# Will this change to a Trainium2 kernel pass its check?

The kernel runs 4 model parts in a row (aimv2, gmlpb, mamba370, rnnt) on the 8 cores of one Trainium2 chip. It is written with Tile and Bass and kept as a source tree under src/, which a build step joins into one file. The check builds it, runs it in the instruction-level simulator with the race detector on, and compares the outputs with a reference. The source before the change passes.

## The change

~~~diff
--- a/src/common/stream.py
+++ b/src/common/stream.py
@@ -1,17 +1,24 @@
 from src.common.arena import RING, SLOT, SLOTS
 from src.common.lanes import Lane
 from src.common.section import finished
+PIECE, WINDOW = 256 * 1024, 3
+def pieces(out, src):
+    if len(out.shape) != 3 or out.shape[0] != 128:
+        return [(out, src)]
+    n = out.shape[1]
+    step = max(1, PIECE // (2 * 128 * out.shape[2]))
+    return [(out[:, i:min(i + step, n), :], src[:, i:min(i + step, n), :]) for i in range(0, n, step)]
 class Stream:
     def __init__(self, k, loads, slots):
         self.k, self.loads, self.next = k, loads, 0
         self.lane = [Lane(k.tc, f"slot{s}") for s in range(SLOTS + 1)]
         self.slot = {load[0]: s for load, s in zip(loads, slots, strict=True)}
         self.holder, self.freed = {}, set()
-        self.credit, self.arrival = {}, {}
+        self.credit, self.arrival, self.going = {}, {}, []
         k.lanes += self.lane
         k.loose |= set(self.lane)
     def restart(self):
-        self.credit, self.arrival = {}, {}
+        self.credit, self.arrival, self.going = {}, {}, []
     def take(self, engine):
         name, shape, _ = self.loads[self.next]
         s = self.slot[name]
@@ -27,8 +34,12 @@
         while upto not in self.holder.values() or self.holder[self.slot[upto]] != upto:
             name, _, parts = self.loads[self.next]
             t, lane = self.take(k.nc.sync), self.lane[self.slot[name]]
-            for where, src in parts(k):
-                lane.dma(k.nc.sync.dma_start(out=t[where], in_=src))
+            for where, whole in parts(k):
+                for out, src in pieces(t[where], whole):
+                    if len(self.going) >= WINDOW:
+                        before, count = self.going[-WINDOW]
+                        before.hold(k.nc.sync, count)
+                    self.going.append((lane, lane.dma(k.nc.sync.dma_start(out=out, in_=src))))
             self.arrival[name] = lane.n
             finished(k, name, (lane, lane.n))
     def ready(self, engine, *names):
--- a/src/schedule.py
+++ b/src/schedule.py
@@ -11,14 +11,14 @@
 from src.rnnt.last import last
 from src.rnnt import loads as rnnt_loads
 LOADS = [*gmlpb_loads.POSITION, *aimv2_loads.FIRST, *mamba_loads.W_IN, *aimv2_loads.DOWN[0],
-         *gmlpb_loads.W_IN, gmlpb_loads.W_OUT[0], aimv2_loads.DOWN[1][0], gmlpb_loads.W_OUT[1], aimv2_loads.DOWN[1][1], mamba_loads.W_OUT[2], aimv2_loads.DOWN[1][2],
+         *gmlpb_loads.W_IN, gmlpb_loads.W_OUT[0], aimv2_loads.DOWN[1][0], gmlpb_loads.W_OUT[1], mamba_loads.W_OUT[2], *aimv2_loads.DOWN[1][1:],
          *mamba_loads.W_OUT[:2], *rnnt_loads.GATES[2:], *rnnt_loads.GATES[:2], *rnnt_loads.DENSE]
 SLOT = [*range(14), 1,
         0, 2, 3,
         4, 5, 6,
         7, 0, 2, 14,
-        8, 10, 9,
-        0, 11, 13, 12,
+        8, 10,
+        0, 9, 11, 13, 12,
         2, 7, 1, 14,
         10, 3, 13, 12, 0]
 def run(k):
~~~

## Review

The change splits loads into pieces with a window of 3 on the sync queue and reorders LOADS and SLOT. How does Stream take slots, wait and report arrival before the change?

~~~text
$ cat -n src/common/stream.py | sed -n '1,80p'
1	from src.common.arena import RING, SLOT, SLOTS
2	from src.common.lanes import Lane
3	from src.common.section import finished
4	class Stream:
5	    def __init__(self, k, loads, slots):
6	        self.k, self.loads, self.next = k, loads, 0
7	        self.lane = [Lane(k.tc, f"slot{s}") for s in range(SLOTS + 1)]
8	        self.slot = {load[0]: s for load, s in zip(loads, slots, strict=True)}
9	        self.holder, self.freed = {}, set()
10	        self.credit, self.arrival = {}, {}
11	        k.lanes += self.lane
12	        k.loose |= set(self.lane)
13	    def restart(self):
14	        self.credit, self.arrival = {}, {}
15	    def take(self, engine):
16	        name, shape, _ = self.loads[self.next]
17	        s = self.slot[name]
18	        old = self.holder.get(s)
19	        assert old is None or old in self.freed, f"{name} would overwrite {old}, which is still in use"
20	        for lane, count in self.credit.pop(s, ()):
21	            lane.hold(engine, count)
22	        self.holder[s] = name
23	        self.next += 1
24	        return self.k.place(name, RING + SLOT * s, shape)
25	    def issue(self, upto):
26	        k = self.k
27	        while upto not in self.holder.values() or self.holder[self.slot[upto]] != upto:
28	            name, _, parts = self.loads[self.next]
29	            t, lane = self.take(k.nc.sync), self.lane[self.slot[name]]
30	            for where, src in parts(k):
31	                lane.dma(k.nc.sync.dma_start(out=t[where], in_=src))
32	            self.arrival[name] = lane.n
33	            finished(k, name, (lane, lane.n))
34	    def ready(self, engine, *names):
35	        for name in names:
36	            if name in self.arrival:
37	                self.lane[self.slot[name]].hold(engine, self.arrival[name])
38	    def release(self, name, lane, count, last=True, also=()):
39	        s = self.slot[name]
40	        arrived = [(self.lane[s], self.arrival[name])] if name in self.arrival else []
41	        finished(self.k, name, *arrived, (lane, count), *also)
42	        if last:
43	            self.credit[s] = ((lane, count), *also)
44	            self.freed.add(name)
~~~

Those lines show take holds the freed slot's credit, asserts the old holder was freed, and issue bumps the slot's lane. Open: how Lane counts and waits.

~~~text
$ cat -n src/common/lanes.py | sed -n '1,80p'
1	class Lane:
2	    def __init__(self, tc, name):
3	        self.sem, self.n, self.seen = tc.alloc_semaphore(name), 0, {}
4	    def restart(self):
5	        self.n, self.seen = 0, {}
6	    def __call__(self, inst, by=1):
7	        inst.then_inc(self.sem, by)
8	        self.n += by
9	        return self.n
10	    def dma(self, inst):
11	        return self(inst, 16)
12	    def hold(self, engine, count=None):
13	        count = self.n if count is None else count
14	        if count > self.seen.get(engine.engine, 0):
15	            engine.wait_ge(self.sem, count)
16	            self.seen[engine.engine] = count
17	class Ring:
18	    def __init__(self, items):
19	        self.items, self.turn = list(items), -1
20	        self.credit = [None] * len(self.items)
21	    def take(self, *engines):
22	        self.turn += 1
23	        credit = self.credit[self.turn % len(self.items)]
24	        for lane, count in credit or ():
25	            for engine in engines:
26	                lane.hold(engine, count)
27	        return self.items[self.turn % len(self.items)]
28	    def give(self, *credit):
29	        self.credit[self.turn % len(self.items)] = credit
30	class Steps:
31	    def __init__(self, k):
32	        self.k, self.at, self.reader = k, {}, {}
33	    def need(self, engine, *names):
34	        for name in names:
35	            lane, count = self.at[name]
36	            lane.hold(engine, count)
37	    def mark(self, name, lane, inst):
38	        self.at[name] = (lane, lane(inst))
39	    def take(self, engine, buffer, reader):
40	        if buffer in self.reader:
41	            self.need(engine, self.reader[buffer])
42	        self.reader[buffer] = reader
~~~

Lane.dma adds 16 per transfer and hold waits for a count. What are the full LOADS and SLOT lists, and in which order does run call the stages?

~~~text
$ cat -n src/schedule.py | sed -n '1,80p'
1	from src.aimv2 import loads as aimv2_loads
2	from src.aimv2.attention import attention
3	from src.aimv2.dense import dense
4	from src.common import exchange, outputs
5	from src.gmlpb import loads as gmlpb_loads
6	from src.gmlpb.config import RUN
7	from src.gmlpb.dense_out import dense_out
8	from src.gmlpb.spatial import spatial
9	from src.mamba370 import loads as mamba_loads
10	from src.mamba370.sequence import sequence
11	from src.rnnt.last import last
12	from src.rnnt import loads as rnnt_loads
13	LOADS = [*gmlpb_loads.POSITION, *aimv2_loads.FIRST, *mamba_loads.W_IN, *aimv2_loads.DOWN[0],
14	         *gmlpb_loads.W_IN, gmlpb_loads.W_OUT[0], aimv2_loads.DOWN[1][0], gmlpb_loads.W_OUT[1], aimv2_loads.DOWN[1][1], mamba_loads.W_OUT[2], aimv2_loads.DOWN[1][2],
15	         *mamba_loads.W_OUT[:2], *rnnt_loads.GATES[2:], *rnnt_loads.GATES[:2], *rnnt_loads.DENSE]
16	SLOT = [*range(14), 1,
17	        0, 2, 3,
18	        4, 5, 6,
19	        7, 0, 2, 14,
20	        8, 10, 9,
21	        0, 11, 13, 12,
22	        2, 7, 1, 14,
23	        10, 3, 13, 12, 0]
24	def run(k):
25	    attention(k)
26	    turn = "R e S t -> S e R t"
27	    exchange.send(k, (k["recv1a"][:], k["send1a"][:], turn), (k["recv1b"][:], k["send1b"][:], turn))
28	    dense(k)
29	    exchange.send(k, (k["recv2"][:], k["gvn"][:].rearrange("p (s f) -> p s f", s=8), f"R (t q) S f -> S (R t) q f;t={RUN}"))
30	    spatial(k)
31	    exchange.send(k, *[(k[f"recv3_{q}"][:], k[f"send3_{q}"][:], "R f S t -> S f R t") for q in range(2)])
32	    dense_out(k)
33	    exchange.send(k, (k["recv4"][:], k["send4"][:], "R p q l -> S p R q l"))
34	    arrived = k.nc.gpsimd.tensor_copy(k["ghalf"][0:1, 0:1], k["recv4"][0:1, 0, 0, 0:1])
35	    early = outputs.gather_early(k, arrived)
36	    sequence(k)
37	    exchange.send(k, *[(k[f"recv5_{f}"][:], k[f"send5_{f}"][:], "R p S l -> S p R l") for f in range(2)])
38	    arrived = k.nc.gpsimd.tensor_copy(k["ghalf"][0:1, 1:2], k["recv5_1"][0:1, 0, 0:1])
39	    with k.tc.issue_after(arrived.ins):
40	        exchange.send(k, *[(k[f"recvb_{i}"][:], k[f"sendb_{i}"][:], "R p S q l -> S p R q l") for i in range(2)])
41	    outputs.store_early(k, *early)
42	    last(k)
43	    outputs.late(k, arrived)
~~~

With the change, hold on going[-3] may wait for a middle count of a slot lane while two later transfers on it are in flight. Hazard A: that wait met by other increments. Hazard B: sync blocks or reorders slots against users. Hazard C: mistaken slot order or memory. What do the docs say on DMA completion and semaphores?

~~~text
$ grep -rnE 'semaphore.*(race|order|DMA)|DMA.*(order|complet|queue)|(order|race).*semaphore' docs
(library or docs, not printed)
~~~

The grep in docs pointed to engines/05-dma-engines.md lines 147 to 152: up to 16 engines of a DMA finish independently, and if two DMAs in flight share a semaphore, early increments from the later one can fill up the count that a wait for the earlier one needs, while data of the earlier one is still missing. Which stages issue, await and release the loads, and with which names and engines?

~~~text
$ grep -rnE '\.issue\(|\.ready\(|\.release\(|stream|\.arrival|\.loose|\.credit' src
src/main.py:5:from src.common.stream import Stream
src/main.py:25:    k.stream = Stream(k, schedule.LOADS, schedule.SLOT)
src/aimv2/down.py:10:        k.stream.ready(nc.tensor, f"down{n}{f // 8}")
src/aimv2/down.py:32:            k.stream.ready(nc.tensor, f"down{n}{f // 8}")
src/aimv2/down.py:41:            k.stream.release(f"down{n}{j}", k.pe, k.pe.n)
src/aimv2/project.py:12:            k.stream.ready(nc.tensor, f"wo{h // 4}")
src/aimv2/project.py:28:                k.stream.release(f"wo{j}", k.pe, c)
src/aimv2/dense.py:21:            k.stream.release(f"wp{h}", *sums.at[f"WS{4 * h + 3}"])
src/aimv2/dense.py:23:        k.stream.issue("wzv")
src/aimv2/dense.py:30:        k.stream.issue("wpg")
src/aimv2/dense.py:38:        k.stream.take(nc.vector)
src/aimv2/dense.py:42:                k.stream.issue(ISSUE[g])
src/aimv2/dense.py:82:        k.stream.issue("wout1")
src/aimv2/attention.py:60:        k.stream.issue("wo0")
src/aimv2/attention.py:62:        k.stream.issue("up2")
src/aimv2/attention.py:104:        k.stream.issue("gate3")
src/aimv2/gate_up.py:20:            k.stream.ready(k.nc.tensor, name)
src/aimv2/gate_up.py:28:                k.stream.release(f"{m}{f // 4}", k.pe, k.pe.n)
src/aimv2/gate_up.py:30:                k.stream.release("gu5", k.pe, k.pe.n)
src/common/section.py:6:    k.stream.restart()
src/common/section.py:10:        ends = [(lane, lane.n) for lane in k.lanes if lane.n and lane not in k.loose]
src/common/kit.py:25:        self.loose = set(self.io)
src/common/stream.py:10:        self.credit, self.arrival = {}, {}
src/common/stream.py:12:        k.loose |= set(self.lane)
src/common/stream.py:14:        self.credit, self.arrival = {}, {}
src/common/stream.py:20:        for lane, count in self.credit.pop(s, ()):
src/common/stream.py:32:            self.arrival[name] = lane.n
src/common/stream.py:36:            if name in self.arrival:
src/common/stream.py:37:                self.lane[self.slot[name]].hold(engine, self.arrival[name])
src/common/stream.py:40:        arrived = [(self.lane[s], self.arrival[name])] if name in self.arrival else []
src/common/stream.py:43:            self.credit[s] = ((lane, count), *also)
src/common/lanes.py:20:        self.credit = [None] * len(self.items)
src/common/lanes.py:23:        credit = self.credit[self.turn % len(self.items)]
src/common/lanes.py:29:        self.credit[self.turn % len(self.items)] = credit
src/common/exchange.py:14:    with k.tc.collective(replica_groups=CORES, shared_outs=[s[0] for s in sets], sems=len(sets), stream="outputs", alternate_barrier_sems=True) as cc:
src/gmlpb/dense_in.py:31:        k.stream.ready(nc.tensor, name)
src/gmlpb/dense_in.py:53:            k.stream.ready(nc.tensor, *[name for name, *_ in pieces])
src/gmlpb/dense_in.py:61:        k.stream.release(f"win{j}", pe, pe.n)
src/gmlpb/dense_out.py:15:        k.stream.ready(nc.tensor, "wout0", "wout1")
src/gmlpb/dense_out.py:29:            k.stream.release(f"wout{h}", pe, c)
(61 lines in all)
~~~

The src grep showed issue, take and release sites, cut at 40 of 61 lines. Where do all issue calls stand and in which stages are the later loads issued?

~~~text
$ grep -rnE 'stream\.(issue|take)\(|\.issue\(' src
src/aimv2/dense.py:23:        k.stream.issue("wzv")
src/aimv2/dense.py:30:        k.stream.issue("wpg")
src/aimv2/dense.py:38:        k.stream.take(nc.vector)
src/aimv2/dense.py:42:                k.stream.issue(ISSUE[g])
src/aimv2/dense.py:82:        k.stream.issue("wout1")
src/aimv2/attention.py:60:        k.stream.issue("wo0")
src/aimv2/attention.py:62:        k.stream.issue("up2")
src/aimv2/attention.py:104:        k.stream.issue("gate3")
src/mamba370/sequence.py:22:        k.stream.issue("rin0")
src/mamba370/sequence.py:111:        k.stream.issue("rin1")
src/rnnt/last.py:33:                k.stream.issue(LOADS[i])
~~~

Which names, shapes and views stand in gmlpb's POSITION, W_IN and W_OUT?

~~~text
$ cat -n src/gmlpb/loads.py | sed -n '1,50p'
1	from src.common.dims import A, AB, ABC, rows_a
2	from src.gmlpb.config import DIM, HALF, OURS, T
3	ALL = slice(None)
4	def _w_in(j):
5	    return lambda k: [(ALL, k.ins["gmlpb_w_in0"][:, 1024 * j:1024 * j + 1024].rearrange("(k p) n -> p k n", p=128))]
6	def _w_pos(h):
7	    def parts(k):
8	        w = k.ins["gmlpb_w_pos0"]
9	        out = [((slice(0, A), c), rows_a(w, T)[4 * h + c]) for c in range(4)]
10	        for lo, n in ((A, 4), (AB, 32)):
11	            rows = w[480:512, :] if n == 4 else w[512:768, :]
12	            out.append((slice(lo, lo + n), rows.rearrange("(c r) s -> r c s", c=8)[:, 4 * h:4 * h + 4]))
13	        return out
14	    return parts
15	def _w_out(h):
16	    def parts(k):
17	        w = k.ins["gmlpb_w_out0"]
18	        whole, pairs = w.rearrange("(c f) n -> f c n", f=OURS)[0:128], w.rearrange("(j h f) n -> h f j n", h=2, f=OURS)[:, 128:192]
19	        if h == 0:
20	            return [(ALL, whole[:, 0:6])]
21	        return [((ALL, slice(0, 2)), whole[:, 6:8]), *[((slice(64 * i, 64 * i + 64), slice(2, 6)), pairs[i]) for i in range(2)]]
22	    return parts
23	POSITION = [(f"wp{h}", [ABC, 4, T], _w_pos(h)) for h in range(2)]
24	W_IN = [(f"win{j}", [128, 4, 1024], _w_in(j)) for j in (1, 2, 0)]
25	W_OUT = [(f"wout{h}", [128, 6, DIM], _w_out(h)) for h in range(2)]
26	def constants(k, lane):
27	    ins, row, start = k.ins, k["brow"], k.nc.sync.dma_start
28	    lane.dma(start(out=row[32:33, :], in_=ins["gmlpb_b_in0"].unsqueeze(0)[:, HALF:2 * HALF]))
29	    lane.dma(start(out=row[96:97, 0:512], in_=ins["gmlpb_b_out0"].unsqueeze(0)))
30	    return lane.n
~~~

Do the simulator's sources describe a check for waits that other increments can meet?

~~~text
$ grep -rnE '[Ss]emaphore race|SemaphoreRace|semaphore_race|in flight|ambiguous' lib/concourse
(library or docs, not printed)
~~~

race_detector.pyi line 42 names SemaphoreRace. What does the DMA page say in full of two transfers in flight on one semaphore?

~~~text
$ cat -n docs/trainium-docs/engines/05-dma-engines.md | sed -n '129,155p'
(library or docs, not printed)
~~~

The DMA page, line 152, shows that a wait for 16·(k+1) can pass before transfer k has fully landed when transfer k+1 is in flight on the same semaphore. issue("rin0") in sequence.py line 22 issues the entries past wout1 up to rin0, whose slots the change keeps. What does sequence.py hold sync on before its issue at line 22?

~~~text
$ cat -n src/mamba370/sequence.py | sed -n '1,60p'
1	from src.aimv2.down import first_pieces
2	from src.common.dims import LN_EXP
3	from src.common.lanes import Steps
4	from src.common.pe import Feed
5	from src.common.section import behind, finished, section
6	from src.gmlpb.spatial import LOADED
7	from src.mamba370 import link, steps
8	from src.mamba370.mix import Mix
9	from src.mamba370.partial import Partial
10	from src.mamba370.project import Project, in_order
11	from src.rnnt import drive, loop
12	from src.rnnt.loads import biases
13	EXP = "exp_and_others"
14	def sequence(k):
15	    nc, bank = k.nc, k.bank
16	    act, dve = (nc.scalar, k.act), (nc.vector, k.dve)
17	    with section(k, "mamba_sequence"):
18	        s = Steps(k)
19	        p, mix, part = Project(k, s), Mix(k, s, bank[5:7]), Partial(k, s)
20	        in_order(k, s)
21	        s.need(nc.sync, "in4")
22	        k.stream.issue("rin0")
23	        rows = biases(k, k.io[0])
24	        p.dense("3", bank[1])
25	        steps.sizes(k, s, bank[7])
26	        part.gain()
27	        p.evac("3", *dve)
28	        p.dense("2", bank[2])
29	        steps.logs(k, s, bank[7])
30	        nc.scalar.preload_act_table_set(EXP)
31	        p.dense("0", bank[0])
32	        p.evac("2", *dve)
33	        steps.softplus(k, s)
34	        steps.run(k, s, bank[7])
35	        p.dense("1", bank[1], "E3")
36	        p.evac("0", *act)
37	        steps.parts(k, s, bank[7])
38	        steps.rows(k, s, bank[7])
39	        p.evac("1", *act)
40	        p.conv("2", bank[3])
41	        steps.rows_out(k, s, bank[7])
42	        p.conv("3", bank[4])
43	        p.tanh("2")
44	        mix.spread(0)
45	        p.silu("2")
46	        mix.spread(1)
47	        p.tanh("3")
48	        mix.cut(0)
49	        p.conv("1", bank[3], "U2")
50	        p.silu("3")
51	        mix.near(0)
52	        mix.cut(1)
53	        p.conv("0", bank[4], "U3")
54	        p.tanh("1")
55	        mix.near(1)
56	        link.links(k, s, [bank[2], bank[0], bank[7]])
57	        p.silu("1")
58	        p.tanh("0")
59	        p.dense("z1", bank[1], "E1")
60	        link.diagonal(k, s)
~~~

sequence.py line 21 holds sync on in4 before the rin0 issue at line 22. Is LOADED small enough that down11 is not read before line 22 of sequence.py?

~~~text
$ grep -rnE LOADED src
src/gmlpb/dense_out.py:6:from src.gmlpb.spatial import FIRST, LOADED
src/gmlpb/dense_out.py:46:        rest = Feed(rest_sums(k, k.bank[2], 0, LOADED))
src/gmlpb/spatial.py:10:LOADED = 8
src/gmlpb/spatial.py:32:        k.first = Feed(first_pieces(k, 1, k.bank[FIRST], 0, LOADED))
src/mamba370/sequence.py:6:from src.gmlpb.spatial import LOADED
src/mamba370/sequence.py:93:        k.first = left = Feed(first_pieces(k, 1, bank[0], LOADED))
src/rnnt/last.py:5:from src.gmlpb.spatial import LOADED
src/rnnt/last.py:14:        rest = Feed(rest_sums(k, k.bank[5], LOADED, 22))
src/build.py:155:LOADED = {}
src/build.py:159:    if name not in LOADED:
src/build.py:162:        LOADED[name] = Module(name)
src/build.py:163:        for m in LOADED[name].imports:
src/build.py:165:    return LOADED[name]
src/build.py:170:    for m in LOADED.values():
src/build.py:177:        return any(x == b or (x not in seen and needs(x, b, seen)) for x in LOADED[a].strong - {a})
src/build.py:183:        m = LOADED[name]
src/build.py:189:    for name in ["src.main", *LOADED]:
src/build.py:196:        out += LOADED[name].joined()
~~~

LOADED is 8, and spatial.py line 32 sets up a Feed of down1 pieces up to LOADED. Where does sequence.py first read down11, which the change swaps with mwos?

~~~text
$ cat -n src/mamba370/sequence.py | sed -n '60,130p'
60	        link.diagonal(k, s)
61	        mix.far(0)
62	        p.silu("0")
63	        link.behind(k, s)
64	        mix.acc = bank[3:5]
65	        mix.spread(2)
66	        mix.skip(0, "U1")
67	        link.turn_values(k, s, bank[7], "behind")
68	        mix.far(1)
69	        mix.cut(2)
70	        mix.join(0)
71	        mix.spread(3)
72	        mix.skip(1, "U0")
73	        p.dense("z0", bank[2], "behind")
74	        k.stream.release("wf", k.pe, k.pe.n)
75	        p.tanh("z1")
76	        link.values(k, s, bank[7])
77	        mix.near(2)
78	        mix.product(0)
79	        mix.cut(3)
80	        mix.join(1)
81	        mix.far(2)
82	        mix.product(1)
83	        p.silu("z1")
84	        p.tanh("z0")
85	        mix.near(3)
86	        mix.join(2)
87	        mix.far(3)
88	        mix.product(2)
89	        p.silu("z0")
90	        mix.finish(0)
91	        nc.scalar.preload_act_table_set(LN_EXP)
92	        s.need(nc.tensor, "behind")
93	        k.first = left = Feed(first_pieces(k, 1, bank[0], LOADED))
94	        left.take(3)
95	        for t in range(4):
96	            part.product(t, 0)
97	        mix.join(3)
98	        mix.product(3)
99	        s.need(nc.tensor, "F0", "X3")
100	        drive.biases(k, "rz")
101	        loop.early(k, loop.R, loop.Z)
102	        mix.finish(1)
103	        s.need(nc.tensor, "F1")
104	        drive.biases(k, "n")
105	        loop.early(k, loop.N)
106	        opened = k.pe.n
107	        for t in range(4):
108	            part.product(t, 1)
109	            part.out(t, *(act if t % 2 else dve))
110	        k.pe.hold(nc.sync, opened)
111	        k.stream.issue("rin1")
112	        left.take(6)
113	        finished(k, ["bank3", "bank4", "bank6"], (k.pe, opened))
114	        finished(k, "bank0", (k.pe, k.pe.n))
115	        for t, b in enumerate((5, 1, 2, 7)):
116	            finished(k, f"bank{b}", s.at[f"O{t}"])
117	        finished(k, ["dtap", "dskip"], s.at["K1"])
118	        finished(k, "gfull", s.at["wo"])
119	        finished(k, "pre", s.at["C0"])
120	        finished(k, "u", s.at["K1"])
121	        finished(k, [f"th{n}" for n in range(4)], s.at["Uz0"])
122	        finished(k, "bmd", (k.io[0], rows))
123	        for f in range(2):
124	            finished(k, f"send5_{f}", s.at[f"F{f}"])
125	            finished(k, f"sendb_{f}", s.at[f"O{2 * f}"], s.at[f"O{2 * f + 1}"])
126	        k.stream.release("mwos", *s.at["Y3"])
127	        behind(k)
~~~

LOADED is 8, so down11 is first read after line 93 of sequence.py, behind its own ready wait; sequence.py shows rin0 at line 22 ahead of it. The detector's exact rule stays unread. The DMA page says a wait for 16·(k+1) can pass early with two DMAs in flight on one semaphore. Does the check report wait_ge on a slot lane?

## Verdict

1. The change cuts parts of loads that have three dimensions and 128 rows into pieces, all signalling the slot's one lane, and makes sync hold the third-last piece's count. It also moves mwos ahead of down11.
2. Reorder: names keep their slots (down11 9, mwos 0). issue("wout1") ends before both, and issue("rin0"), sequence.py line 22, covers both. LOADED is 8, so down11 is first read after line 93, behind ready in down.py line 10. Old holders of slots 0 and 9 were not traced to their releases; that part stays open, with low weight.
3. Blocking: the new hold waits for transfers already started on sync, which need nothing later on sync. A deadlock is unlikely.
4. Memory: place uses the same offset and shape; slices cover all rows of dimension 1. Consumers hold lane.n after the last piece.
5. Counts: before, the only count that stream.py held on a slot lane was a load's final one. wp0 has 4+2 parts on lane slot0. Before its fourth part, sync holds slot0 >= 16 while parts two and three are in flight and add 32 more.
6. lanes.py adds 16 per transfer. The DMA page says the up to 16 engines of a DMA finish independently, so increments of later pieces can meet 16 before the first piece has landed. The detector's Rust rule was not read. This weighs most: the wait is likely reported, as a semaphore race.

Forecast: semaphore race.

## The check

~~~text
tile_stack_aimv2_gmlpb_mamba370_rnnt.py: 51 modules, 2280 lines
E   concourse.bass_interp.WorkerRaceCondition: Worker process crashed during simulation: 1 (exit code 1), 2 (exit code 1), 3 (exit code 1), 4 (exit code 1), 5 (exit code 1), 6 (exit code 1), 7 (exit code 1), 8 (exit code 1)
E   Worker 1 raised bass_rust.SemaphoreRace: SP (I-139) waits for semaphore $121 slot0 >= 16, which can be met by SP (I-135) (incremented it to 16) and also by SP (I-137) (incremented it to 48): on hardware the wait may pass after either.
E   (The other workers' errors are in this exception's `raised`, and on stderr.)
1 failed
~~~

## Finding the cause

The output showed slot0 >= 16 on SP, met at 16 by I-135 and at 48 by I-137, as traced. One cure to try is a semaphore for each transfer in flight, so the section borders matter. Which lines of the Tile page describe tile_critical and its done counts?

~~~text
$ grep -rnE 'done=|[Cc]ritical section|done' docs/trainium-docs/programming-models/02-tile.md
(library or docs, not printed)
~~~

Where does tile.py define tile_critical and its treatment of done?

~~~text
$ grep -rnE 'def tile_critical|def alloc_semaphore|done:|`done`|done\b.*sem' lib/concourse/tile.py
(nothing)
~~~

Which lines of src use stream.lane, arrival or loose outside stream.py?

~~~text
$ grep -rnE '\.lane\b|\.lane\[|arrival|\.loose|k\.lanes|alloc_semaphore|Lane\(' src
src/common/section.py:4:    for lane in k.lanes:
src/common/section.py:10:        ends = [(lane, lane.n) for lane in k.lanes if lane.n and lane not in k.loose]
src/common/section.py:14:        for lane in k.lanes:
src/common/kit.py:22:        self.pe, self.act, self.dve, self.pool = self.engine_lanes = [Lane(tc, n) for n in ("pe", "act", "dve", "pool")]
src/common/kit.py:23:        self.io = [Lane(tc, f"io{i}") for i in range(16)]
src/common/kit.py:25:        self.loose = set(self.io)
src/common/stream.py:14:        self.lane = [Lane(k.tc, f"slot{s}") for s in range(SLOTS + 1)]
src/common/stream.py:17:        self.credit, self.arrival, self.going = {}, {}, []
src/common/stream.py:18:        k.lanes += self.lane
src/common/stream.py:19:        k.loose |= set(self.lane)
src/common/stream.py:21:        self.credit, self.arrival, self.going = {}, {}, []
src/common/stream.py:36:            t, lane = self.take(k.nc.sync), self.lane[self.slot[name]]
src/common/stream.py:43:            self.arrival[name] = lane.n
src/common/stream.py:47:            if name in self.arrival:
src/common/stream.py:48:                self.lane[self.slot[name]].hold(engine, self.arrival[name])
src/common/stream.py:51:        arrived = [(self.lane[s], self.arrival[name])] if name in self.arrival else []
src/common/lanes.py:3:        self.sem, self.n, self.seen = tc.alloc_semaphore(name), 0, {}
~~~

Of the greps, the tile.py one found nothing, the page grep pointed to lines 116 to 160, and the src grep showed the slot lanes used in stream.py and section.py. What do those page lines say of sections that share a semaphore?

~~~text
$ cat -n docs/trainium-docs/programming-models/02-tile.md | sed -n '138,172p'
(library or docs, not printed)
~~~

Does one lane per window place, held before each reuse, clear the reported race?

The message names SP waiting for slot0 >= 16, met by I-135, which raised it to 16, and by I-137, which raised it to 48. In stream.py every piece of a load signals the lane of its slot, 16 each. The changed line before.hold(k.nc.sync, count) waits for the third-last piece's count. On wp0's fourth part that count is 16, with parts two and three already started, so their single engines' increments can reach 16 before the first part has landed. Before the change, the only count that stream.py held on a slot lane was a load's final one. The cure gives each of the three window places its own lane, and sync holds that lane's full count before it starts the next piece on it. A load then records its last count on each lane it used.

~~~diff
--- a/src/common/stream.py
+++ b/src/common/stream.py
@@ -1,4 +1,4 @@
-from src.common.arena import RING, SLOT, SLOTS
+from src.common.arena import RING, SLOT
 from src.common.lanes import Lane
 from src.common.section import finished
 PIECE, WINDOW = 256 * 1024, 3
@@ -11,14 +11,14 @@
 class Stream:
     def __init__(self, k, loads, slots):
         self.k, self.loads, self.next = k, loads, 0
-        self.lane = [Lane(k.tc, f"slot{s}") for s in range(SLOTS + 1)]
+        self.lane, self.turn = [Lane(k.tc, f"load{i}") for i in range(WINDOW)], 0
         self.slot = {load[0]: s for load, s in zip(loads, slots, strict=True)}
         self.holder, self.freed = {}, set()
-        self.credit, self.arrival, self.going = {}, {}, []
+        self.credit, self.arrival = {}, {}
         k.lanes += self.lane
         k.loose |= set(self.lane)
     def restart(self):
-        self.credit, self.arrival, self.going = {}, {}, []
+        self.credit, self.arrival = {}, {}
     def take(self, engine):
         name, shape, _ = self.loads[self.next]
         s = self.slot[name]
@@ -33,22 +33,22 @@
         k = self.k
         while upto not in self.holder.values() or self.holder[self.slot[upto]] != upto:
             name, _, parts = self.loads[self.next]
-            t, lane = self.take(k.nc.sync), self.lane[self.slot[name]]
+            t, at = self.take(k.nc.sync), {}
             for where, whole in parts(k):
                 for out, src in pieces(t[where], whole):
-                    if len(self.going) >= WINDOW:
-                        before, count = self.going[-WINDOW]
-                        before.hold(k.nc.sync, count)
-                    self.going.append((lane, lane.dma(k.nc.sync.dma_start(out=out, in_=src))))
-            self.arrival[name] = lane.n
-            finished(k, name, (lane, lane.n))
+                    lane = self.lane[self.turn % WINDOW]
+                    self.turn += 1
+                    lane.hold(k.nc.sync)
+                    at[lane] = lane.dma(k.nc.sync.dma_start(out=out, in_=src))
+            self.arrival[name] = tuple(at.items())
+            finished(k, name, *self.arrival[name])
     def ready(self, engine, *names):
         for name in names:
-            if name in self.arrival:
-                self.lane[self.slot[name]].hold(engine, self.arrival[name])
+            for lane, count in self.arrival.get(name, ()):
+                lane.hold(engine, count)
     def release(self, name, lane, count, last=True, also=()):
         s = self.slot[name]
-        arrived = [(self.lane[s], self.arrival[name])] if name in self.arrival else []
+        arrived = self.arrival.get(name, ())
         finished(self.k, name, *arrived, (lane, count), *also)
         if last:
             self.credit[s] = ((lane, count), *also)
~~~

The check likely passes: each load lane has at most one transfer in flight, so one increment alone can meet each wait, and readers hold up to three lanes. The weakest point is the untraced release of the earlier holders of slots 0 and 9, and Tile's treatment of lanes shared by sections.

~~~text
tile_stack_aimv2_gmlpb_mamba370_rnnt.py: 51 modules, 2280 lines
Relative error of output 0 in the simulator: 3.613e-03
Relative error of output 1 in the simulator: 5.555e-03
Relative error of output 2 in the simulator: 7.398e-03
Relative error of output 3 in the simulator: 8.639e-03
1 passed
~~~

The fix was run again with one part left out at a time (lines of the changed kernel):
- src/common/stream.py:1: not needed, the check passes without it.
- src/common/stream.py:14: needed; without it: E   AttributeError: 'common_stream__Stream' object has no attribute 'turn'
- src/common/stream.py:17: not needed, the check passes without it.
- src/common/stream.py:21: not needed, the check passes without it.
- src/common/stream.py:36: needed; without it: E   NameError: name 'at' is not defined
- src/common/stream.py:39: needed; without it: E   NameError: name 'lane' is not defined
- src/common/stream.py:47: needed; without it: E   TypeError: '>' not supported between instances of 'tuple' and 'int'
- src/common/stream.py:51: needed; without it: E   TypeError: '>' not supported between instances of 'int' and 'tuple'

What is left of the fix, which passes:

~~~diff
--- a/src/common/stream.py
+++ b/src/common/stream.py
@@ -11,7 +11,7 @@
 class Stream:
     def __init__(self, k, loads, slots):
         self.k, self.loads, self.next = k, loads, 0
-        self.lane = [Lane(k.tc, f"slot{s}") for s in range(SLOTS + 1)]
+        self.lane, self.turn = [Lane(k.tc, f"load{i}") for i in range(WINDOW)], 0
         self.slot = {load[0]: s for load, s in zip(loads, slots, strict=True)}
         self.holder, self.freed = {}, set()
         self.credit, self.arrival, self.going = {}, {}, []
@@ -33,22 +33,22 @@
         k = self.k
         while upto not in self.holder.values() or self.holder[self.slot[upto]] != upto:
             name, _, parts = self.loads[self.next]
-            t, lane = self.take(k.nc.sync), self.lane[self.slot[name]]
+            t, at = self.take(k.nc.sync), {}
             for where, whole in parts(k):
                 for out, src in pieces(t[where], whole):
-                    if len(self.going) >= WINDOW:
-                        before, count = self.going[-WINDOW]
-                        before.hold(k.nc.sync, count)
-                    self.going.append((lane, lane.dma(k.nc.sync.dma_start(out=out, in_=src))))
-            self.arrival[name] = lane.n
-            finished(k, name, (lane, lane.n))
+                    lane = self.lane[self.turn % WINDOW]
+                    self.turn += 1
+                    lane.hold(k.nc.sync)
+                    at[lane] = lane.dma(k.nc.sync.dma_start(out=out, in_=src))
+            self.arrival[name] = tuple(at.items())
+            finished(k, name, *self.arrival[name])
     def ready(self, engine, *names):
         for name in names:
-            if name in self.arrival:
-                self.lane[self.slot[name]].hold(engine, self.arrival[name])
+            for lane, count in self.arrival.get(name, ()):
+                lane.hold(engine, count)
     def release(self, name, lane, count, last=True, also=()):
         s = self.slot[name]
-        arrived = [(self.lane[s], self.arrival[name])] if name in self.arrival else []
+        arrived = self.arrival.get(name, ())
         finished(self.k, name, *arrived, (lane, count), *also)
         if last:
             self.credit[s] = ((lane, count), *also)
~~~

## Why

In the changed src/common/stream.py, each piece of a load adds 16 to the semaphore of the load's slot, and from a section's fourth piece on SP first waits for the third-last piece's count. The check raised SemaphoreRace: SP waits for slot0 >= 16, which can be met by I-135 (to 16) and also by I-137 (to 48). With one lane per window place, and SP holding its full count before each reuse, the check passed, with the new load order kept. The fix replaced slot lanes and window wait together, so the runs do not isolate either part. In these runs, a wait on a middle count failed when later transfers on its semaphore had started without waiting for that count; waits on a load's final counts, and on a lane's full count before its next transfer, held.

Read before the verdict: src/common/stream.py:1-80, src/common/lanes.py:1-80, src/schedule.py:1-80, src/gmlpb/loads.py:1-50, docs/trainium-docs/engines/05-dma-engines.md:129-155, src/mamba370/sequence.py:1-60, src/mamba370/sequence.py:60-130.
